# Will this change to a Trainium2 kernel pass its check?

The kernel runs 3 model parts in a row (pythia, gemma, granited) on the 8 cores of one Trainium2 chip. It is written with Tile and Bass and kept as a source tree under src/, which a build step joins into one file. The check builds it, runs it in the instruction-level simulator with the race detector on, and compares the outputs with a reference. The source before the change passes.

## The change

~~~diff
--- a/src/common/columns.py
+++ b/src/common/columns.py
@@ -3,37 +3,31 @@
 from src.common.order import run_script
 from src.common.sums import add_on_dve, add_on_pe
 class Columns:
-    def __init__(self, layer, window, plan, got, residual, output, late, stored_by_all):
-        self.L, self.window, self.plan, self.got, self.residual = layer, window, plan, got, residual
-        self.output, self.stored_by_all = output, stored_by_all
-        widths = [c for regions in plan for region in regions for c in region]
-        self.late = len(widths) - late
+    def __init__(self, layer, window, plan, got, residual, output, late, by_all):
+        self.L, self.window, self.got, self.residual, self.output = layer, window, got, residual, output
+        widths = [c for _, _, split in plan for c in split]
         self.pitch = 2 * CORES * max(widths)
         self.rooms = [max(widths[n::2]) for n in range(2)]
-        self.count, self.last = 0, []
+        self.chunks = []
+        for n, (i, f0, split) in enumerate(plan):
+            region = Region(self, i, f0, sum(split) * CORES, n >= len(plan) - by_all)
+            for k, c in enumerate(split):
+                count = len(self.chunks)
+                self.chunks.append(Chunk(region, count, sum(split[:k]), c, count >= len(widths) - late))
     @staticmethod
     def arrivals(plan):
-        return sum(1 + len(region) for regions in plan for region in regions)
-    def run_tile(self, i, script, matmuls, others):
-        chunks, f0 = [], 0
-        for split in self.plan[i]:
-            region = Region(self, i, f0, sum(split) * CORES)
-            for k, c in enumerate(split):
-                chunks.append(Chunk(region, self.count, sum(split[:k]), c, self.count >= self.late))
-                self.count += 1
-            f0 += region.width
-        of = lambda k: chunks[k : k + 1] if k >= 0 else self.last
+        return sum(1 + len(split) for _, _, split in plan)
+    def run(self, script, matmuls, others):
         run_script(script, {
-            "m": lambda k: [matmuls(chunk) for chunk in of(k)],
-            "s": lambda k: [chunk.scatter() for chunk in of(k)],
-            "r": lambda k: [chunk.reduce() for chunk in of(k)],
-            "g": lambda k: [chunk.region.gather() for chunk in of(k)],
+            "m": lambda k: matmuls(self.chunks[k]),
+            "s": lambda k: self.chunks[k].scatter(),
+            "r": lambda k: self.chunks[k].reduce(),
+            "g": lambda k: self.chunks[k].region.gather(),
             **others,
         })
-        self.last = chunks[-1:]
 class Region:
-    def __init__(self, columns, i, f0, width):
-        self.columns, self.i, self.f0, self.width = columns, i, f0, width
+    def __init__(self, columns, i, f0, width, by_all):
+        self.columns, self.i, self.f0, self.width, self.by_all = columns, i, f0, width, by_all
         self.c, self.slot = width // CORES, f0 // CORES
         self.got, self.every = columns.got[:, i, f0 : f0 + width], columns.output.tile[:, i, f0 : f0 + width]
         self.mine = None
@@ -41,19 +35,19 @@
         columns, c = self.columns, self.c
         columns.window.gather(self.every.rearrange("p (r c) -> p r c", c=c), self.mine[:, 0:c], GATHER)
         where = slice(self.i * P, (self.i + 1) * P), slice(self.f0, self.f0 + self.width)
-        by_all = self.i == len(columns.plan) - 1 and self.f0 >= columns.stored_by_all
-        columns.window.behind_arrival(columns.output.store(where, self.every, by_all))
+        columns.window.behind_arrival(columns.output.store(where, self.every, self.by_all))
 class Chunk:
     def __init__(self, region, n, at, c, late):
         self.region, self.n, self.at, self.c, self.late = region, n, at, c, late
         self.width = c * CORES
         self.got = region.got[:, at * CORES : at * CORES + self.width].rearrange("p (r c) -> p r c", c=c)
-    def of_weight(self, w, f, width):
+    def of_weight(self, w, first, f, width):
         r = self.region
+        f0 = r.f0 - first
         if self.c == r.c:
-            return w[:, r.f0 + f : r.f0 + f + width]
+            return w[:, f0 + f : f0 + f + width]
         ranks = slice(f // self.c, (f + width) // self.c)
-        return w[:, r.f0 : r.f0 + r.width].rearrange("p (r c) -> p r c", c=r.c)[:, ranks, self.at : self.at + self.c]
+        return w[:, f0 : f0 + r.width].rearrange("p (r c) -> p r c", c=r.c)[:, ranks, self.at : self.at + self.c]
     def place_part(self):
         columns = self.region.columns
         self.part = columns.L.place("part", [P, self.width], BF16, self.n % 3 * columns.pitch)
@@ -65,7 +59,7 @@
         r, columns, c = self.region, self.region.columns, self.c
         L, nc = columns.L, columns.L.nc
         if self.late:
-            total = L.bank("summed", (P, c), n=self.n % 8)[:]
+            total = L.bank("summed", (P, c), n=(self.n + 1) % 8)[:]
             add_on_pe(nc, total, [L.ident[:]] * CORES, self.got)
         else:
             scratch = L.small(f"scratch{self.n % 2}", [P, 4, columns.rooms[self.n % 2]], F32)[:, :, 0:c]
--- a/src/gemma/plan.py
+++ b/src/gemma/plan.py
@@ -15,7 +15,7 @@
     "tables": area(166.25, 3.25, "p_out", "g_late"),
     "x_rows": area(169.5, 2.25, "p_out", "g_late"),
     "sums": area(171.75, 2.75, "p_out", "r2e"),
-    "w_gu0": area(0, 27, "g_attn", "r0c"),
+    "w_gu0": area(0, 27, "p_outb", "r0c"),
     "recv_o": area(27, 18, "g_attn", "g_mid"),
     "part_o": area(45, 9, "g_attn", "g_mid"),
     "xT": area(57.5, 13.5, "g_attn", "g_k"),
--- a/src/gemma/stage_attention.py
+++ b/src/gemma/stage_attention.py
@@ -66,6 +66,5 @@
     L.qT = L.place("qT", [P, 2, NCH, TC], BF16)
     L.kT = L.place("kT", [P, 2, NCH, TC], BF16)
     L.kv_mine = L.place("kv_mine", [P, NCH, 2, TC], BF16)
-    L.loads.until("gate_up00")
     run_script(STEPS, {**TABLE, **others, "open_end": open_first}, L, nc=L.nc)
 
--- a/src/pythia/loads.py
+++ b/src/pythia/loads.py
@@ -2,6 +2,7 @@
 from src.common.stream import Load
 from src.common.weights import Weight, by_partition
 from src.pythia.config import D, FC, HW, K, KT, MIX_TILES, MT, NT, Q, V
+from src.pythia.plan import SPLIT
 HALVES = ((0, KT // 2), (KT // 2, KT))
 UP_CUTS = tuple((k, k + 4) for k in range(0, KT, 4))
 DOWN_CUTS = tuple((m, m + 2) for m in range(0, MT, 2))
@@ -39,9 +40,14 @@
         L.w_up.load(by_partition(L.ins["w_up"])),
     ]
 def late_loads(L):
-    w_o = L.tile("w_o", [P, 3, D], BF16, "w_o")
-    L.w_down = Weight(L, "w_down", D, DOWN_CUTS)
-    down = L.w_down.load(by_partition(L.ins["w_down"]))
-    moves = [(w_o[0 : r1 - r0, n, :], L.ins["w_o"][r0:r1, :]) for n, (r0, r1) in enumerate(MIX_TILES)]
-    return [Load("late", [w_o, *down.tiles], moves + down.moves)]
+    L.w_down, L.w_o = [], []
+    for half in range(2):
+        cols = slice(half * SPLIT, (half + 1) * SPLIT)
+        w_o = L.tile(f"w_o{half}", [P, 3, SPLIT], BF16, f"w_o{half}")
+        w_down = Weight(L, f"w_down{half}", SPLIT, DOWN_CUTS)
+        L.w_o.append(w_o)
+        L.w_down.append(w_down)
+        down = w_down.load(by_partition(L.ins["w_down"])[:, :, cols])
+        moves = [(w_o[0 : r1 - r0, n, :], L.ins["w_o"][r0:r1, cols]) for n, (r0, r1) in enumerate(MIX_TILES)]
+        yield Load(f"late{half}", [w_o, *down.tiles], moves + down.moves)
 
--- a/src/pythia/plan.py
+++ b/src/pythia/plan.py
@@ -15,17 +15,19 @@
     "prob": area(165, 8, "p_attn", "p_up"),
     "pt": area(173, 4, "p_attn", "p_up"),
     "qkt": area(177, 8, "p_norm", "p_up"),
-    "mixt": area(185, 3, "p_attn", "p_out"),
+    "mixt": area(185, 3, "p_attn", "p_outb"),
     "mix": area(188, 1.25, "p_attn", "p_up"),
     "tables": area(189.25, 3.75, "p_norm", "p_up"),
-    "small": area(193, 13.75, "p_norm", "p_out"),
-    "w_down": area(0, 50, "p_up", "p_out"),
-    "w_o": area(127.5, 15, "p_up", "p_out"),
-    "hid": area(142.5, 10, "p_up", "p_out"),
-    "xbs": area(50, 5, "p_out"),
-    "xs": area(55, 2.5, "p_out"),
-    "got": area(57.5, 20, "p_out"),
-    "part": area(174.5, 10.5, "p_out"),
+    "small": area(193, 13.75, "p_norm", "p_outb"),
+    "w_down0": area(0, 25, "p_up", "p_out"),
+    "w_o0": area(25, 7.5, "p_up", "p_out"),
+    "w_down1": area(32.5, 25, "p_up", "p_outb"),
+    "w_o1": area(127.5, 7.5, "p_up", "p_outb"),
+    "hid": area(142.5, 10, "p_up", "p_outb"),
+    "xbs": area(135, 5, "p_out", "p_outb"),
+    "xs": area(140, 2.5, "p_out", "p_outb"),
+    "got": area(57.5, 20, "p_out", "p_outb"),
+    "part": area(174.5, 7.5, "p_out", "p_outb"),
     "warming": banks(7, 1, "p_norm"),
     "vectors": banks(0, 1, "p_norm"),
     "angles": banks(4, 1, "p_norm"),
@@ -36,9 +38,11 @@
     "scores": banks(0, 8, "p_attn", "p_up"),
     "mixed": banks(0, 3, "p_attn", "p_up"),
     "up": banks(0, 2, "p_up"),
-    "summed": banks(0, 8, "p_out"),
+    "summed": banks(0, 8, "p_out", "p_outb"),
 }
 SCORES, MIXED = (0, 1, 4, 4), (0, 0, 2, 2)
-CHUNKS = (((224,), (96,)),) * (NT - 1) + (((96,), (112, 64), (32, 16)),)
-WINDOWS = {"out_window": Spec({"got": ("got", [P, NT, D])}, Columns.arrivals(CHUNKS))}
+SPLIT = D // 2
+REGIONS = [(i, 0, (160,)) for i in range(NT)] + [(i, SPLIT, (160,)) for i in range(NT - 1)]
+REGIONS += [(NT - 1, SPLIT, (96,)), (NT - 1, SPLIT + 768, (48, 16))]
+WINDOWS = {"out_window": Spec({"got": ("got", [P, NT, D])}, Columns.arrivals(REGIONS))}
 
--- a/src/pythia/stage_attention.py
+++ b/src/pythia/stage_attention.py
@@ -26,7 +26,7 @@
     run_script(BESIDE_QKV, {**TABLE, "n": mlp_norm}, L, bulk=qkv_woven(L))
 def run_up(L):
     L.copy = L.nc.vector.tensor_copy
-    L.stream.follow("pythia", late_loads(L)).until("late")
+    L.stream.follow("pythia", late_loads(L)).until("late1")
     alloc_hid(L)
     run_script(BESIDE_UP, TABLE, L, bulk=up_woven(L))
     up_alone(L)
--- a/src/pythia/stage_out.py
+++ b/src/pythia/stage_out.py
@@ -4,10 +4,10 @@
 from src.common.names import ALU, BF16, CORES, F32, P
 from src.common.pe import accumulate
 from src.pythia.config import D, HW, MIX_TILES, NT
-from src.pythia.plan import CHUNKS
-SCRIPT = "m0 s0 r-1 g-1 m1 s1 r0 g0"
-LAST_SCRIPT = (
-    "m0 s0 r-1 g-1 m1 s1 r0 g0 m2 s2 r1 m3 s3 m4 s4 tx00 tx01 xe00 xe01 r2 g2 tx02 xe02 k0 r3 v0 r4 g4 qa0"
+from src.pythia.plan import REGIONS, SPLIT
+SCRIPT = (
+    "m0 s0 gain m1 s1 r0 g0 m2 s2 r1 g1 m3 half s3 r2 g2 m4 s4 r3 g3 m5 s5 r4 g4 m6 s6 r5 g5 m7 s7 r6 g6 m8 s8 m9 s9 "
+    "tx00 tx01 xe00 xe01 r7 g7 tx02 xe02 k0 r8 v0 r9 g9 qa0"
 )
 def load_residual(L):
     nc, ins = L.nc, L.ins
@@ -18,35 +18,33 @@
     xbs = L.tile("xbs", [P, NT, HW], F32, "xbs")
     bias = L.small("bias_s", [P, HW], F32)
     for tiles in (slice(0, NT - 1), slice(NT - 1, NT)):
-        at = f0 = 0
-        for c in map(sum, CHUNKS[tiles][0]):
+        for _, f0, split in [region for region in REGIONS if region[0] == tiles.start]:
+            c, at = sum(split), f0 // CORES
             cols = bass.ds(pid * c + f0, c)
             L.stream.load(nc.sync, xs[:, tiles, at : at + c], x[:, tiles, cols])
             for n, name in enumerate(("b_o", "b_down")):
                 L.stream.load(nc.sync, bs[:, n, at : at + c], ins[name][cols].partition_broadcast(P))
-            at, f0 = at + c, f0 + c * CORES
         nc.gpsimd.tensor_tensor(out=bias[:], in0=bs[:, 0, :], in1=bs[:, 1, :], op=ALU.add)
         for t in range(NT)[tiles]:
             nc.gpsimd.tensor_tensor(out=xbs[:, t, :], in0=xs[:, t, :], in1=bias[:], op=ALU.add)
 def begin(L):
     L.y = Output.place(L, "y0", [P, NT, D])
     L.open_window("out_window", L.y.tile)
-    L.columns = Columns(L, L.out_window, CHUNKS, L.got, L.xbs, L.y, late=3, stored_by_all=768)
+    L.columns = Columns(L, L.out_window, REGIONS, L.got, L.xbs, L.y, late=3, by_all=2)
     L.next_bank = 2
-def run_tile(L, i, others):
-    L.columns.run_tile(i, SCRIPT if i < NT - 1 else LAST_SCRIPT, lambda chunk: chunk_matmuls(L, chunk), others)
+def run(L, others):
+    L.columns.run(SCRIPT, lambda chunk: chunk_matmuls(L, chunk), others)
 def chunk_matmuls(L, chunk):
-    tok = slice(chunk.region.i * P, (chunk.region.i + 1) * P)
-    part = chunk.place_part()
+    r = chunk.region
+    tok, half = slice(r.i * P, (r.i + 1) * P), r.f0 // SPLIT
+    part, w_o, w_down = chunk.place_part(), L.w_o[half], L.w_down[half]
     w = max(w for w in range(1, 513) if chunk.width % w == 0)
     for f in range(0, chunk.width, w):
         ps = L.bank("summed", (P, w), n=L.next_bank % 8)
         L.next_bank += 1
-        pairs = [
-            (L.mixt[0 : r1 - r0, j, tok], chunk.of_weight(L.w_o[0 : r1 - r0, j, :], f, w))
-            for j, (r0, r1) in enumerate(MIX_TILES)
-        ]
-        pairs += [(hid[:, m_, tok], chunk.of_weight(L.w_down[m], f, w)) for m, (hid, m_) in enumerate(L.hid)]
+        of = lambda rows: chunk.of_weight(rows, half * SPLIT, f, w)
+        pairs = [(L.mixt[0 : r1 - r0, j, tok], of(w_o[0 : r1 - r0, j, :])) for j, (r0, r1) in enumerate(MIX_TILES)]
+        pairs += [(hid[:, m_, tok], of(w_down[m])) for m, (hid, m_) in enumerate(L.hid)]
         accumulate(L.nc, ps[:], pairs)
         L.nc.scalar.copy(part[:, f : f + w], ps[:])
 
--- a/src/schedule.py
+++ b/src/schedule.py
@@ -9,15 +9,17 @@
 from src.pythia import stage_attention as pythia_attention
 from src.pythia import stage_norm as pythia_norm
 from src.pythia import stage_out as pythia_out
-from src.pythia.config import NT
 from src.pythia.plan import WINDOWS
-STAGES = "p_norm p_attn p_up p_out g_attn g_k g_o g_mid g_late g_d0 g_d1 g_d2 g_d3 g_rows".split()
+STAGES = "p_norm p_attn p_up p_out p_outb g_attn g_k g_o g_mid g_late g_d0 g_d1 g_d2 g_d3 g_rows".split()
 STAGES += [f"r{l}{part}" for l in range(3) for part in "abcde"]
 SHARED = {
     "consts": area(206.75, 1, "p_norm", "r2e"),
     "y0": area(77.5, 20, "p_out", "g_attn"),
     "y1": area(161.5, 4.5, "g_late", "r0a"),
 }
+def half(program, gemma):
+    program.arena.enter("p_outb")
+    gemma.loads.until("gate_up00")
 def run(program):
     enter = program.arena.enter
     pythia, gemma, granited = Layer(program, "pythia", WINDOWS), Gemma(program), Granited(program)
@@ -31,11 +33,9 @@
     gemma.load_early()
     pythia_out.begin(pythia)
     gemma.build_early()
-    first = gemma_attention.first_steps(gemma, pythia.y)
-    for i in range(NT):
-        pythia_out.run_tile(pythia, i, first)
-        if i == 0:
-            spread_gain_a(gemma)
+    pythia_out.run(pythia, {
+        **gemma_attention.first_steps(gemma, pythia.y), "gain": lambda: spread_gain_a(gemma), "half": lambda: half(program, gemma),
+    })
     enter("g_attn")
     gemma_attention.run(gemma, {"early": lambda L: granited.load_early()})
     enter("g_d0")
~~~

## Review

The change splits the output projection of pythia into two column halves and adds a stage p_outb. To start, which files does src/ hold, and where do the arena, the stages and the weights live?

~~~text
$ wc -l src/*
     1 src/NAME
   206 src/build.py
    90 src/common/arena.py
    10 src/common/attention.py
    77 src/common/columns.py
    28 src/common/consts.py
   106 src/common/exchange.py
    20 src/common/handover.py
    17 src/common/names.py
    41 src/common/norms.py
    25 src/common/order.py
    31 src/common/pe.py
    51 src/common/program.py
    21 src/common/relay.py
    38 src/common/rows.py
    73 src/common/stream.py
    12 src/common/sums.py
    21 src/common/weights.py
    53 src/gemma/attention.py
    28 src/gemma/config.py
    31 src/gemma/layer.py
    72 src/gemma/loads.py
    95 src/gemma/oproj.py
    88 src/gemma/plan.py
    65 src/gemma/qkv.py
    70 src/gemma/stage_attention.py
    73 src/gemma/stage_down.py
    40 src/gemma/stage_up.py
    27 src/gemma/tables.py
    72 src/granited/attend.py
    21 src/granited/config.py
    35 src/granited/layer.py
    41 src/granited/loads.py
    50 src/granited/mlp.py
    52 src/granited/plan.py
    76 src/granited/project.py
    46 src/granited/residual.py
    73 src/granited/stage_decoder.py
    76 src/granited/tables.py
    15 src/main.py
    69 src/pythia/attention.py
    32 src/pythia/config.py
    46 src/pythia/loads.py
    33 src/pythia/mlp.py
    52 src/pythia/norm.py
    43 src/pythia/plan.py
    24 src/pythia/qkv.py
    32 src/pythia/stage_attention.py
    90 src/pythia/stage_norm.py
    51 src/pythia/stage_out.py
    43 src/pythia/tables.py
    44 src/schedule.py
  2626 total
~~~

The listing showed src/common/arena.py with 90 lines and src/common/stream.py with 73. How does the arena place a tile, and what happens to the bytes when a stage is entered?

~~~text
$ cat -n src/common/arena.py | sed -n '1,80p'
1	from itertools import combinations
2	from typing import NamedTuple
3	import concourse.bass as bass
4	from src.common.names import F32, P, size_of
5	KB = 1024
6	SBUF_BYTES = 831 * 256
7	BANK = 2048
8	PSUM_BYTES = 8 * BANK
9	DMA_ALIGN = 256
10	class Area(NamedTuple):
11	    start: int
12	    size: int
13	    first: str
14	    last: str
15	    banks: bool = False
16	    def meets(self, other):
17	        return self.start < other.start + other.size and other.start < self.start + self.size
18	def area(start_kb, size_kb, first, last=None):
19	    return Area(int(start_kb * KB), int(size_kb * KB), first, last or first)
20	def banks(start, count, first, last=None):
21	    return Area(start * BANK, count * BANK, first, last or first, banks=True)
22	class Arena:
23	    def __init__(self, tc, stages, plans):
24	        self.tc, self.order = tc, {stage: n for n, stage in enumerate(stages)}
25	        self.areas = {(owner, name): a for owner, plan in plans.items() for name, a in plan.items()}
26	        self.now, self.stage = 0, stages[0]
27	        self.check()
28	    def check(self):
29	        for who, a in self.areas.items():
30	            assert a.start + a.size <= (PSUM_BYTES if a.banks else SBUF_BYTES), f"area {who} ends too high"
31	        sbuf = {who: a for who, a in self.areas.items() if not a.banks}
32	        for (x, a), (y, b) in combinations(sbuf.items(), 2):
33	            together = self.order[a.first] <= self.order[b.last] and self.order[b.first] <= self.order[a.last]
34	            assert not (together and a.meets(b)), (
35	                f"areas {x} and {y} are live together and share bytes; free then: "
36	                + str(self.free(max(a.first, b.first, key=self.order.get)))
37	            )
38	    def free(self, stage):
39	        n, at, gaps = self.order[stage], 0, []
40	        live = [a for a in self.areas.values() if not a.banks and self.order[a.first] <= n <= self.order[a.last]]
41	        for a in sorted(live) + [Area(SBUF_BYTES, 0, stage, stage)]:
42	            if a.start > at:
43	                gaps.append((at / KB, (a.start - at) / KB))
44	            at = max(at, a.start + a.size)
45	        return gaps
46	    def __enter__(self):
47	        self._sb = self.tc.tile_pool(name="arena", bufs=1)
48	        self._ps = self.tc.tile_pool(name="banks", bufs=1, space=bass.MemoryType.PSUM)
49	        self.sb, self.ps = self._sb.__enter__(), self._ps.__enter__()
50	        return self
51	    def __exit__(self, *args):
52	        self._ps.__exit__(*args)
53	        self._sb.__exit__(*args)
54	    def enter(self, stage):
55	        assert self.order[stage] >= self.now, stage
56	        self.now, self.stage = self.order[stage], stage
57	    def tile(self, owner, name, shape, dtype, at, bufs):
58	        a = self.areas[owner, name]
59	        assert self.order[a.first] <= self.now <= self.order[a.last], f"{owner}'s area {name} is not live"
60	        slot = -(-size_of(shape, dtype) // BANK) * BANK if a.banks else size_of(shape, dtype)
61	        assert at + bufs * slot <= a.size, f"{owner}'s area {name} is too small"
62	        place = f"{owner}_{name}_{at}"
63	        pool = self.ps if a.banks else self.sb
64	        return pool.tile(list(shape), dtype, name=place, tag=place, bufs=bufs, offset=a.start + at)
65	class Places:
66	    def __init__(self, arena, owner):
67	        self.arena, self.owner, self.shelves = arena, owner, {}
68	    def place(self, area, shape, dtype, at=0, bufs=1):
69	        assert at % 32 == 0, (area, at)
70	        return self.arena.tile(self.owner, area, shape, dtype, at, bufs)
71	    def bank(self, area, shape=(P, 512), dtype=F32, n=0):
72	        return self.arena.tile(self.owner, area, shape, dtype, n * BANK, 1)
73	    def ring(self, area, shape, dtype=F32):
74	        return self.arena.tile(self.owner, area, shape, dtype, 0, self.arena.areas[self.owner, area].size // BANK)
75	    def shelf(self, area):
76	        if area not in self.shelves:
77	            self.shelves[area] = Shelf(self, area)
78	        return self.shelves[area]
79	class Shelf:
80	    def __init__(self, places, area):
~~~

The listing showed src/common/stream.py, which the change reaches through follow and until. How do follow and until issue the loads, and what does the list of late_loads, a generator after the change, mean there?

~~~text
$ cat -n src/common/stream.py | sed -n '1,73p'
1	from collections import deque
2	from contextlib import contextmanager
3	from src.common.order import behind
4	LANES = 16
5	PACED = 8
6	class Load:
7	    def __init__(self, key, tiles, moves, pace=0):
8	        self.key, self.moves, self.pace = key, moves, pace
9	        self.tiles = tiles if isinstance(tiles, list) else [tiles]
10	class Stream:
11	    def __init__(self, tc):
12	        self.tc, self.nc = tc, tc.nc
13	        self.ring = deque(tc.alloc_semaphore(f"lane{n}") for n in range(LANES))
14	        self.seen = []
15	    def take(self, n):
16	        lanes = [self.ring[i] for i in range(n)]
17	        self.ring.rotate(-n)
18	        return lanes
19	    @contextmanager
20	    def section(self, name):
21	        done = {}
22	        with self.tc.tile_critical(name=name, done=done) as section:
23	            yield Section(self, done, section)
24	        self.seen.append(section)
25	    def follow(self, owner, loads):
26	        return LoadList(self, owner, loads)
27	    def load(self, queue, out, in_):
28	        self.seen.append(queue.dma_start(out=out, in_=in_).ins)
29	    def hold_section(self, section, inst, why):
30	        behind(self.tc, section, inst.ins, why)
31	class Section:
32	    def __init__(self, stream, done, critical):
33	        self.stream, self.done, self.critical = stream, done, critical
34	        self.count, self.paced, self.turn = {}, None, 0
35	    def issue(self, load):
36	        sp, last = self.stream.nc.sync, {}
37	        if load.pace:
38	            self.paced = self.paced or self.stream.take(PACED)
39	        else:
40	            (lane,) = self.stream.take(1)
41	            if lane in self.count:
42	                sp.wait_ge(lane, self.count[lane])
43	        for out, in_ in load.moves:
44	            if load.pace:
45	                lane = self.paced[self.turn % load.pace]
46	                self.turn += 1
47	            if load.pace and lane in self.count:
48	                sp.wait_ge(lane, self.count[lane])
49	            sp.dma_start(out=out, in_=in_).then_inc(lane, 16)
50	            self.count[lane] = last[lane] = self.count.get(lane, 0) + 16
51	        for lane, count in last.items():
52	            self.done.setdefault((lane, count), []).extend(load.tiles)
53	        return last
54	class LoadList:
55	    def __init__(self, stream, owner, loads):
56	        self.stream, self.owner, self.loads = stream, owner, iter(loads)
57	        self.tiles, self.sections = {}, 0
58	    def issue(self, name, loads):
59	        with self.stream.section(f"{self.owner}_{name}") as section:
60	            for load in loads:
61	                section.issue(load)
62	        self.tiles.update((load.key, load.tiles[0]) for load in loads)
63	        return section.critical
64	    def until(self, key):
65	        loads = []
66	        while not loads or loads[-1].key != key:
67	            loads.append(next(self.loads))
68	        return self.issue(key if isinstance(key, str) else "_".join(map(str, key)), loads)
69	    def some(self, n):
70	        self.sections += 1
71	        return self.issue(f"some{self.sections}", [next(self.loads) for _ in range(n)])
72	    def __getitem__(self, key):
73	        return self.tiles[key]
~~~

The listing showed src/gemma/plan.py with 88 lines; the change moves w_gu0 there to stage p_outb. Which areas of gemma and which bytes lie there in p_out and after?

~~~text
$ cat -n src/gemma/plan.py | sed -n '1,80p'
1	from src.common.arena import area, banks
2	from src.common.exchange import Spec
3	from src.common.names import CORES, P
4	from src.gemma.config import DS, NCH, TC
5	AREAS = {
6	    "w_k": area(97.5, 4.5, "p_out", "g_k"),
7	    "w_v": area(102, 4.5, "p_out", "g_k"),
8	    "w_q": area(106.5, 9, "p_out", "g_k"),
9	    "w_o": area(115.5, 9, "p_out", "g_mid"),
10	    "rotary": area(124.5, 2, "p_out", "g_mid"),
11	    "gain_row": area(152.5, 4.5, "p_out", "g_attn"),
12	    "gain_a": area(157, 4.5, "p_out", "g_k"),
13	    "kv_all": area(161.5, 4, "p_out", "g_o"),
14	    "mask": area(165.5, 0.75, "p_out", "g_o"),
15	    "tables": area(166.25, 3.25, "p_out", "g_late"),
16	    "x_rows": area(169.5, 2.25, "p_out", "g_late"),
17	    "sums": area(171.75, 2.75, "p_out", "r2e"),
18	    "w_gu0": area(0, 27, "g_attn", "r0c"),
19	    "recv_o": area(27, 18, "g_attn", "g_mid"),
20	    "part_o": area(45, 9, "g_attn", "g_mid"),
21	    "xT": area(57.5, 13.5, "g_attn", "g_k"),
22	    "qT": area(71, 2, "g_attn", "g_o"),
23	    "kT": area(73, 2, "g_attn", "g_o"),
24	    "kv_mine": area(75, 2, "g_attn", "g_o"),
25	    "h2T0": area(127.5, 4.5, "g_attn", "g_late"),
26	    "h2T": area(132, 13.5, "g_attn", "r1e"),
27	    "a_work": area(174.5, 14, "g_attn", "g_late"),
28	    "q_work": area(193, 4, "g_attn", "g_o"),
29	    "junk": area(147.5, 5, "g_attn"),
30	    "xT_first": area(188.5, 4.5, "p_out", "g_attn"),
31	    "small": area(198.5, 8.25, "g_attn", "r2e"),
32	    "w_gu1a": area(77.5, 13.5, "g_k", "r1c"),
33	    "w_gu1b": area(91, 13.5, "g_o", "r1c"),
34	    "w_gu2a": area(57.5, 13.5, "g_o", "r1e"),
35	    "w_gu2b": area(104.5, 10.5, "g_o", "r1e"),
36	    "w_gu2c": area(147.5, 3, "g_o", "r1e"),
37	    "act0": area(145.5, 1, "g_mid", "g_late"),
38	    "act1": area(145.5, 1.5, "g_rows", "r1e"),
39	    "hid0": area(54.25, 2.25, "g_mid", "g_d3"),
40	    "hid1": area(47.5, 6.75, "g_rows", "r2e"),
41	    "w_down00": area(150.5, 10.25, "g_o", "g_d0"),
42	    "w_down01": area(115.5, 10.25, "g_late", "g_d1"),
43	    "w_down02": area(27, 10.25, "g_late", "g_d2"),
44	    "w_down03": area(37.25, 10.25, "g_late", "g_d3"),
45	    "w_down10": area(77.5, 10.25, "r1d", "r2e"),
46	    "w_down11": area(57.5, 10.25, "r2a", "r2e"),
47	    "w_down12": area(104.5, 10.25, "r2a", "r2e"),
48	    "w_down13": area(132, 10.25, "r2a", "r2e"),
49	    "recv0": area(188.5, 4.5, "g_late", "r2e"),
50	    "recv1": area(87.75, 4.5, "r1d", "r2e"),
51	    "recv2": area(92.25, 4.5, "r1d", "r2e"),
52	    "recv3": area(96.75, 4.5, "r1d", "r2e"),
53	    "part": area(193, 4.5, "g_d0", "r2e"),
54	    "o_mine": area(174.5, 2.25, "g_d0", "r2e"),
55	    "work": area(176.75, 3.5, "g_d0", "r2e"),
56	    "rows2": area(142.25, 4.5, "r2c", "r2e"),
57	    "rows3": area(161.5, 4.5, "r2c", "r2e"),
58	    "acc": banks(0, 4, "p_out", "g_late"),
59	    "turned": banks(4, 2, "p_out", "g_late"),
60	    "short": banks(6, 2, "p_out", "g_late"),
61	    "acc_beside": banks(0, 2, "g_d0", "r2e"),
62	    "turned_beside": banks(2, 1, "g_d0", "r2e"),
63	    "short_beside": banks(3, 1, "g_d0", "r2e"),
64	}
65	GATE_UP = (
66	    ((0, 18, "w_gu0"),), ((0, 9, "w_gu1a"), (9, 18, "w_gu1b")),
67	    ((0, 9, "w_gu2a"), (9, 16, "w_gu2b"), (16, 18, "w_gu2c")),
68	)
69	SCRATCH = {
70	    "junk": {"junk": 1}, "q_work": {"by_cos": 1, "by_sin": 1, "rotated": 4},
71	    "a_work": {
72	        "s": 2, "prob": 2, "probT": 2, "mix_mine": 2, "yg": 2, "junk_y": 1, "h2": 1, "h2_left": 1, "x1t": 3,
73	        "neg_max": 3, "sums": 3, "inv": 3, "st": 4, "su": 4, "r1": 4, "r2": 4,
74	    },
75	}
76	WINDOWS = {
77	    "pair": Spec({
78	        "kv_all": ("kv_all", [P, NCH, 2, 2, TC]),
79	        "x_rows": ("x_rows", [P, NCH, DS]),
80	    }, arrivals=2 * NCH, counted=True),
~~~

The listing showed src/pythia/plan.py with 43 lines. Which areas and banks does pythia hold before the change, above all those that the diff leaves out?

~~~text
$ cat -n src/pythia/plan.py | sed -n '1,43p'
1	from src.common.arena import area, banks
2	from src.common.columns import Columns
3	from src.common.exchange import Spec
4	from src.common.names import P
5	from src.pythia.config import D, NT
6	AREAS = {
7	    "w_qkv": area(0, 37.5, "p_norm", "p_attn"),
8	    "ha": area(37.5, 20, "p_norm", "p_attn"),
9	    "w_up": area(57.5, 50, "p_norm", "p_up"),
10	    "hm": area(107.5, 20, "p_norm", "p_up"),
11	    "x": area(127.5, 20, "p_norm"),
12	    "xn": area(147.5, 10, "p_norm"),
13	    "qkv": area(157.5, 7.5, "p_norm", "p_up"),
14	    "rows": area(165, 7.5, "p_norm"),
15	    "prob": area(165, 8, "p_attn", "p_up"),
16	    "pt": area(173, 4, "p_attn", "p_up"),
17	    "qkt": area(177, 8, "p_norm", "p_up"),
18	    "mixt": area(185, 3, "p_attn", "p_out"),
19	    "mix": area(188, 1.25, "p_attn", "p_up"),
20	    "tables": area(189.25, 3.75, "p_norm", "p_up"),
21	    "small": area(193, 13.75, "p_norm", "p_out"),
22	    "w_down": area(0, 50, "p_up", "p_out"),
23	    "w_o": area(127.5, 15, "p_up", "p_out"),
24	    "hid": area(142.5, 10, "p_up", "p_out"),
25	    "xbs": area(50, 5, "p_out"),
26	    "xs": area(55, 2.5, "p_out"),
27	    "got": area(57.5, 20, "p_out"),
28	    "part": area(174.5, 10.5, "p_out"),
29	    "warming": banks(7, 1, "p_norm"),
30	    "vectors": banks(0, 1, "p_norm"),
31	    "angles": banks(4, 1, "p_norm"),
32	    "biases": banks(6, 2, "p_norm"),
33	    "x_turned": banks(4, 3, "p_norm"),
34	    "proj": banks(0, 8, "p_norm", "p_attn"),
35	    "turned": banks(3, 1, "p_norm", "p_up"),
36	    "scores": banks(0, 8, "p_attn", "p_up"),
37	    "mixed": banks(0, 3, "p_attn", "p_up"),
38	    "up": banks(0, 2, "p_up"),
39	    "summed": banks(0, 8, "p_out"),
40	}
41	SCORES, MIXED = (0, 1, 4, 4), (0, 0, 2, 2)
42	CHUNKS = (((224,), (96,)),) * (NT - 1) + (((96,), (112, 64), (32, 16)),)
43	WINDOWS = {"out_window": Spec({"got": ("got", [P, NT, D])}, Columns.arrivals(CHUNKS))}
~~~

The listing showed src/gemma/loads.py with 72 lines. Which loads stand before gate_up00 in the stream of gemma, and which areas do they need?

~~~text
$ cat -n src/gemma/loads.py | sed -n '1,72p'
1	from src.common.names import BF16, CORES, P
2	from src.common.stream import Load
3	from src.common.weights import Weight, by_partition, stacked
4	from src.gemma.config import D, DS, HD, JG, KD, MJ, NCH, NG, TC
5	from src.gemma.plan import GATE_UP
6	def gain_row(L):
7	    L.gain_row = L.place("gain_row", [1, D], BF16)
8	    return Load("gain_row", L.gain_row, [(L.gain_row[:], L.ins["g_a"][:].unsqueeze(0))])
9	def gains(L):
10	    L.gains_raw = L.shelf("tables").tile("gains_raw", [P, 3, DS], BF16)
11	    rows = [CORES, P // CORES, DS]
12	    return Load("gains", L.gains_raw, [
13	        (L.gains_raw[:, i, :], L.ins[name][:].rearrange("(b o f) -> b o f", b=CORES, o=1).to_broadcast(rows))
14	        for i, name in enumerate(("g_a2", "g_m", "g_m2"))
15	    ])
16	def rotary_tables(L, c):
17	    n, chunks = (1, slice(0, 1)) if c == 0 else (NCH - 1, slice(1, NCH))
18	    table = L.place("rotary", [P, 2, n, P], BF16, c * 512)
19	    L.rotary.append(table)
20	    return Load(f"rotary{c}", table, [
21	        (table[:, i], L.ins[name][:, :].rearrange("(c t) e -> t c e", t=TC)[:, chunks])
22	        for i, name in enumerate(("cos", "sin"))
23	    ])
24	def gate_up(L, g, n, pace):
25	    cols = JG * P
26	    first, end, where = GATE_UP[g][n]
27	    w = L.place(where, [P, end - first, 2, cols], BF16)
28	    L.w_gu.setdefault(g, {}).update((k, (w, k - first)) for k in range(first, end))
29	    srcs = [
30	        L.ins[name][:, g * cols : (g + 1) * cols].rearrange("(r f) c -> r f c", r=CORES)
31	        for name in ("w_gate", "w_up")
32	    ]
33	    moves = []
34	    for j in range(2):
35	        ks = [k for k in range(first, min(end, 2 * CORES)) if k % 2 == j]
36	        for part in (ks[0:5], ks[5:10]):
37	            moves += [
38	                (
39	                    w[:, part[0] - first : part[-1] - first + 1 : 2, m, :],
40	                    src[part[0] // 2 : part[-1] // 2 + 1, j * P : (j + 1) * P, :].rearrange("r p c -> p r c"),
41	                )
42	                for m, src in enumerate(srcs) if part
43	            ]
44	    for k in range(max(first, 2 * CORES), end):
45	        left = 2 * P + 16 * (k % 2)
46	        moves += [(w[:, k - first, m, :], src[:, left : left + 16, :]) for m, src in enumerate(srcs)]
47	    return Load(f"gate_up{g}{n}", w, moves, pace)
48	def w_down(L, late, n):
49	    w = L.w_down[late, n] = L.place(f"w_down{late}{n}", [P, MJ, 2 * DS], BF16)
50	    src = L.ins["w_down"][:, :].rearrange("(g p i) c -> g p i c", g=NG, i=JG)
51	    return Load(f"w_down{late}{n}", w, [
52	        (w[:, JG * g : JG * (g + 1), :], src[g][:, :, 2 * DS * n : 2 * DS * (n + 1)]) for g in range(NG)
53	    ], pace=6)
54	def all_loads(L):
55	    yield gain_row(L)
56	    L.w_k, L.w_v = (Weight(L, name, P, ((0, KD),)) for name in ("w_k", "w_v"))
57	    L.w_q = Weight(L, "w_q", HD, ((0, KD // 2), (KD // 2, KD)))
58	    L.w_o = Weight(L, "w_o", D, ((0, 1), (1, 2)))
59	    yield L.w_k.load(by_partition(L.ins["w_k"]))
60	    yield L.w_v.load(by_partition(L.ins["w_v"]))
61	    yield rotary_tables(L, 0)
62	    for half in range(2):
63	        yield L.w_q.load(by_partition(L.ins["w_q"]), half)
64	    yield rotary_tables(L, 1)
65	    yield L.w_o.load(stacked(L.ins["w_o"]))
66	    yield gains(L)
67	    for g, tiles in enumerate(GATE_UP):
68	        for n in range(len(tiles)):
69	            yield gate_up(L, g, n, pace=6)
70	    for late in range(2):
71	        for n in range(CORES // 2):
72	            yield w_down(L, late, n)
~~~

The static areas for p_outb do not clash in the printed plans: w_gu0 ends at 27 KB, w_down1 spans 32.5 to 57.5, got starts at 57.5. Hazards to settle: reuse of 0 to 27 KB, banks, part buffers, window counts, sync queue order. How does the window in src/common/exchange.py count arrivals?

~~~text
$ cat -n src/common/exchange.py | sed -n '1,80p'
1	from typing import NamedTuple
2	import concourse.bass as bass
3	from concourse.libnrt import PhysicalAddress, get_dma_mask_from_physical, logical_to_physical_core_id
4	from src.common.names import CORES, ENG, GROUP
5	from src.common.order import no_dep
6	GATHER = "R p f -> S p R f"
7	SCATTER = "R p S f -> S p R f"
8	RING = 64
9	IN_FLIGHT = 6
10	DMA_ENGINES = 16
11	class Spec(NamedTuple):
12	    buffers: dict
13	    arrivals: int
14	    counted: bool = False
15	    @property
16	    def slots(self):
17	        return self.arrivals + (IN_FLIGHT if self.counted else 0)
18	class Exchange:
19	    def __init__(self, tc):
20	        self.tc, self.nc = tc, tc.nc
21	        self.sent = []
22	        self.seen = []
23	        self.windows = 0
24	    def open(self, name, buffers, slots, counted=False):
25	        self.windows += 1
26	        return Window(self, name, buffers, slots, counted)
27	    def settle(self, left=0):
28	        while len(self.sent) > left:
29	            self.wait_sent(0)
30	    def settle_key(self, key):
31	        for i in reversed(range(len(self.sent))):
32	            if self.sent[i][4] == key:
33	                self.wait_sent(i)
34	    def wait_sent(self, i):
35	        window, slot, n, source, _ = self.sent.pop(i)
36	        window.cc.wait_inc(slot, n, acquire_for_writing=[source], block_collective=True)
37	        window.free_sent.append(slot)
38	class Window:
39	    def __init__(self, exchange, name, buffers, slots, counted):
40	        self.exchange, self.counted = exchange, counted
41	        every = [b[:] for b in buffers]
42	        sems = RING if exchange.windows == 1 else slots
43	        with exchange.tc.collective(replica_groups=GROUP, sems=sems, shared_outs=every, stream=name) as cc:
44	            cc.wait_entry_barrier(synchronizes=every)
45	        self.cc, self.free, self.free_sent = cc, list(cc.sems)[-slots:], []
46	    def slot(self):
47	        return self.free.pop(0)
48	    def sent_slot(self):
49	        if not self.counted:
50	            return None
51	        self.exchange.settle(IN_FLIGHT - 1)
52	        return self.free_sent.pop() if self.free_sent else self.slot()
53	    def gather(self, out, in_, pattern, key=None, **sizes):
54	        self._broadcast("repeat", out, in_, pattern, key, sizes)
55	    def scatter(self, out, in_, pattern, key=None, **sizes):
56	        self._broadcast("rearrange", out, in_, pattern, key, sizes)
57	    def _broadcast(self, form, out, in_, pattern, key, sizes):
58	        sent, recv = self.sent_slot(), self.slot()
59	        inc = self.cc.remote_dma_broadcast_einops(
60	            out, in_, remote_sem=recv, local_sem=sent, sizes=sizes or None, **{form: pattern}
61	        )
62	        self.exchange.seen.append(self.cc.wait_inc(recv, inc, acquire=[out]).ins)
63	        if self.counted:
64	            n = self.exchange.nc.gpsimd.remote_dma_broadcast_local_sem_inc
65	            self.exchange.sent.append((self, sent, n, in_, key))
66	        else:
67	            self.exchange.seen.append(self.cc.last_trigger.ins)
68	    def send(self, moves_of, engines, out, source, arrivals, key=None):
69	        sent, recv = self.sent_slot(), self.slot()
70	        ends = set()
71	        for arm in self.exchange.tc.SwitchCoreId([ENG.Pool], n=128):
72	            rank = arm.logical % CORES
73	            moves = moves_of(rank)
74	            self.cc.remote_dma_fused(transfers_to(arm, moves, recv.sem, engines), local_sem=sent)
75	            ends.add(len(moves) * engines)
76	            if arrivals(rank):
77	                self.cc.wait_inc(recv, arrivals(rank), acquire=[out])
78	        (end,) = ends
79	        self.exchange.sent.append((self, sent, end, source, key))
80	    def to_pair(self, halves, mine):
~~~

The slots of a window are the last of its semaphores, as many as its arrivals and 6 more if it is counted, and the first window takes 64; a window that is not counted passes no local semaphore. The change lowers arrivals from 20 to 19 (7 x 2 + 2 + 3). In src/gemma/layer.py, what do load_early and build_early issue, that is, how far does the load list stand when half runs?

~~~text
$ cat -n src/gemma/layer.py | sed -n '1,31p'
1	from src.common.names import BF16, F32
2	from src.common.program import Layer
3	from src.common.rows import RowLayout
4	from src.gemma.loads import all_loads
5	from src.gemma.plan import SCRATCH, WINDOWS
6	from src.gemma.tables import build_mask
7	class Gemma(Layer):
8	    def __init__(self, program):
9	        super().__init__(program, "gemma", WINDOWS)
10	        self.rotary, self.beside = [], ""
11	        for name in (
12	            "xT ps_x ps_kv ps_q rotated ps_rot ps_s s neg_max sums prob ps_p probT ps_o mix_mine ps_y "
13	            "part_o ps_sum yg st_mine total r1 r2 h2 h2_left ps_h ps_left x1t x1t_ready ps_u act w_gu w_down part ps_y2 y2"
14	        ).split():
15	            setattr(self, name, {})
16	    def scratch(self, tag, shape, dtype):
17	        ((area, bufs),) = ((area, tags[tag]) for area, tags in SCRATCH.items() if tag in tags)
18	        return self.shelf(area).tile(tag, shape, dtype, bufs)
19	    def acc(self, shape):
20	        return self.ring("acc" + self.beside, shape, F32)
21	    def turned(self, shape, dtype=BF16):
22	        return self.ring("turned" + self.beside, shape, dtype)
23	    def short(self, shape):
24	        return self.ring("short" + self.beside, shape, F32)
25	    def load_early(self):
26	        self.loads = self.stream.follow("gemma", all_loads(self))
27	        self.loads.until("gains")
28	    def build_early(self):
29	        self.open_window("pair")
30	        build_mask(self)
31	        self.layout = RowLayout(self.nc, self.shelf("sums"), self.shelf("tables"), self.ident)
~~~

load_early runs the list to gains, so gate_up00 is the next load in half. In the one script the gemma steps tx, xe, k, v and qa stand after m9 and s9, woven with r7, r8 and r9. In src/gemma/qkv.py, which tiles and banks do they take and what of y0 do they read?

~~~text
$ cat -n src/gemma/qkv.py | sed -n '1,65p'
1	from src.common.attention import rotate as turn
2	from src.common.names import ACTF, ALU, BF16, F32, P
3	from src.common.norms import inverse_root_pool, mean_plus_eps, square_sum
4	from src.common.pe import accumulate, transposes
5	from src.gemma.config import D, EPS, KD, TC
6	from src.gemma.tables import rotary
7	def step_sq(L, c):
8	    junk = L.scratch("junk", [P, D], BF16)
9	    square_sum(L.nc, junk[:], L.x.tile[:, c, 0:D], L.ss_x[:, c : c + 1])
10	def step_rs(L, c):
11	    mean_plus_eps(L.nc, L.r_x[:, c : c + 1], L.ss_x[:, c : c + 1], D, EPS)
12	def step_rp(L, c):
13	    r = L.r_x[:, c : c + 1]
14	    inverse_root_pool(L.nc, r, r, L.consts.columns[-0.5][:])
15	def step_tx(L, c, g):
16	    tp = L.ps_x[c, g] = L.turned([P, 6, TC])
17	    x = L.x.tile[:, c, 0:D].rearrange("t (p k) -> t k p", k=KD)
18	    transposes(L.nc, [(tp[:, i, :], x[:, 6 * g + i, :]) for i in range(6)], L.ident[:])
19	def step_xe(L, c, g):
20	    if c not in L.xT:
21	        L.xT[c] = L.place("xT", [P, KD, TC], BF16, bufs=3) if c else L.place("xT_first", [P, KD, TC], BF16)
22	    ks = slice(6 * g, 6 * g + 6)
23	    L.nc.vector.tensor_tensor(L.xT[c][:, ks, :], L.ps_x[c, g][:], L.gain_a[:, ks, :], ALU.mult)
24	def project(L, ps, c, w, first=0, end=KD):
25	    pairs = [(L.xT[c][:, k, :], w[k]) for k in range(first, end)]
26	    accumulate(L.nc, ps, pairs, start=(first == 0), stop=(end == KD))
27	def step_k(L, c):
28	    L.ps_kv[c] = L.acc([P, 2, P])
29	    project(L, L.ps_kv[c][:, 0, :], c, L.w_k)
30	def step_v(L, c):
31	    project(L, L.ps_kv[c][:, 1, :], c, L.w_v)
32	def step_kve(L, c):
33	    L.nc.scalar.activation(L.kv_mine[:, c], L.ps_kv[c][:], ACTF.Copy, scale=L.r_x[:, c : c + 1])
34	def step_kvx(L, c):
35	    halves = L.kv_all[:, c].rearrange("p h m f -> p h (m f)")
36	    L.pair.to_pair(halves, L.kv_mine[:, c].rearrange("p m f -> p (m f)"))
37	def rotate(L, c, who, multiply):
38	    by = []
39	    for i, tag in enumerate(("by_cos", "by_sin")):
40	        by.append(L.scratch(tag, [P, 2, P], F32))
41	        multiply(by[i][:], rotary(L, i, c).unsqueeze(1).to_broadcast([P, 2, P]))
42	    rot = L.rotated[who, c] = L.scratch("rotated", [P, 2, P], BF16)
43	    turn(L.nc, *([t[:, half] for half in range(2)] for t in (rot, *by)))
44	def step_rk(L, c):
45	    rotate(L, c, "k", lambda out, table: L.nc.vector.tensor_tensor(
46	        out, L.kv_all[:, c, :, 0, :], table, ALU.mult))
47	def step_qa(L, c):
48	    L.ps_q[c] = L.acc([P, 2, P])
49	    project(L, L.ps_q[c][:], c, L.w_q, end=KD // 2)
50	def step_q(L, c):
51	    project(L, L.ps_q[c][:], c, L.w_q, first=KD // 2)
52	def step_rq(L, c):
53	    rotate(L, c, "q", lambda out, table: L.nc.vector.scalar_tensor_tensor(
54	        out, L.ps_q[c][:], L.r_x[:, c : c + 1], table, ALU.mult, ALU.mult))
55	def transpose_rotated(L, c, who):
56	    tp = L.ps_rot[who, c] = L.turned([P, 2, TC])
57	    transposes(L.nc, [(tp[:, half, :], L.rotated[who, c][:, half, :]) for half in range(2)], L.ident[:])
58	def step_tk(L, c):
59	    transpose_rotated(L, c, "k")
60	def step_tq(L, c):
61	    transpose_rotated(L, c, "q")
62	def step_ke(L, c):
63	    L.nc.vector.tensor_copy(L.kT[:, :, c, :], L.ps_rot["k", c][:])
64	def step_qe(L, c):
65	    L.nc.scalar.copy(L.qT[:, :, c, :], L.ps_rot["q", c][:])
~~~

Pace 6 takes 8 of 16 lanes and uses 6, and late_loads takes one lane more than before, so gate_up00 meets the lane of late0. Which pages of docs/ state how sections with done share a semaphore?

~~~text
$ grep -rnE 'done=|done section|critical.*semaphore|semaphore.*critical' docs
(library or docs, not printed)
~~~

The grep pointed to docs/trainium-docs/programming-models/02-tile.md, lines 135 to 160: counts start at the entry of a section, so sections may share a semaphore. What must the kernel order itself there, and can the body still wait in the sync queue?

~~~text
$ cat -n docs/trainium-docs/programming-models/02-tile.md | sed -n '133,168p'
(library or docs, not printed)
~~~

By 02-tile.md line 157, when sections list the same semaphore in done=, the later one's increments are held back until the earlier one's count is reached, so the lane shared by late0 and gate_up00 is ordered. In the Tile page, what is said of pool tiles at fixed offsets that share bytes, on which the reuse of 0 to 27 KB and of the banks rests?

~~~text
$ grep -rnE 'offset=|overlapping offset|share bytes|shares bytes' docs/trainium-docs/programming-models/02-tile.md
(library or docs, not printed)
~~~

Page 02-tile.md line 48 says that a first write waits for the last use of tiles written earlier on its bytes, and stage_out.py keeps its banks in order. Tile's scheduler and pythia's mlp.py were not read. Does the changed kernel pass the check?

## Verdict

1. The change splits w_o and w_down by columns, runs ten chunks as one script and loads gate_up00 at half. Before, w_gu0 started in g_attn.
2. Bytes: w_down0 and w_o0 fill 0 to 32.5 KB and are read by chunks 0 to 3, traced before half. w_gu0 takes 0 to 27 KB; 02-tile.md line 48 makes its first write wait for their last use. w_down1 (32.5 to 57.5) ends where got starts; xbs, xs and hid follow w_o1 without overlap.
3. Part: the pitch is 2 x 8 x 160 = 2560 bytes, three fit 7.5 KB. As before, chunk n is placed after the reduce of n-3, whose part it reuses.
4. Counts: 7 x 2 + 2 + 3 = 19 arrivals match 10 scatters and 9 gathers.
5. Banks: chunks 0 to 6 take 28, so chunk 7 takes 6 and 7, chunk 8 takes 0, chunk 9 takes 1. The totals take (n+1) % 8 = 0, 1, 2. k0 takes bank 0 after r7. No total meets the live k0 tile.
6. Lanes: gate_up00 now meets the lane of late0; 02-tile.md line 157 orders that.
7. Queue: the sync body waits for chunk 3, which likely needs nothing behind it. This weighs most; no cycle was found. The scheduler's own order was not read and stays open.

Forecast: passes.

## The check

~~~text
tile_stack_pythia_gemma_granited.py: 50 modules, 2472 lines
Relative error of output 0 in the simulator: 3.907e-03
Relative error of output 1 in the simulator: 6.517e-03
Relative error of output 2 in the simulator: 7.707e-03
1 passed
~~~

## What the pass rests on

The check passed, which leaves open what its safety rests on. One candidate is the bank of the late totals, raised by one so that r8 between k0 and v0 misses bank 0. What does 02-tile.md say of a tile placed on the bytes of one that is used again later?

~~~text
$ cat -n docs/trainium-docs/programming-models/02-tile.md | sed -n '46,84p'
(library or docs, not printed)
~~~

Line 48 of 02-tile.md makes the first write of a tile wait for the last use of earlier tiles on its bytes; line 62 names a deadlock for a single instruction whose read tile and written tile share bytes. Does r8 on bank 0 wait on v0, which the script places after it?

Chunk 8 reduces at r8, between k0 and v0. k0 opens the first slot of the acc ring, bank 0, and v0 and kve0 use that same tile later. With (n + 1) % 8 the total of chunk 8 lies in bank 1. With n % 8 it lies in bank 0, so its first write by the tensor engine must wait for kve0, while v0 stands behind it on the same engine. Tile's scheduler should find that wait and refuse the kernel as a deadlock over tile slots.

~~~diff
--- a/src/common/columns.py
+++ b/src/common/columns.py
@@ -59,7 +59,7 @@
         r, columns, c = self.region, self.region.columns, self.c
         L, nc = columns.L, columns.L.nc
         if self.late:
-            total = L.bank("summed", (P, c), n=(self.n + 1) % 8)[:]
+            total = L.bank("summed", (P, c), n=self.n % 8)[:]
             add_on_pe(nc, total, [L.ident[:]] * CORES, self.got)
         else:
             scratch = L.small(f"scratch{self.n % 2}", [P, 4, columns.rooms[self.n % 2]], F32)[:, :, 0:c]
~~~

The build should stop in Tile's scheduler with a deadlock over tile slots: the total of chunk 8 in bank 0 likely waits for the k0 tile, which v0 and kve0 still use. The 8 cores should not run.

~~~text
tile_stack_pythia_gemma_granited.py: 50 modules, 2472 lines
E   concourse.bass_interp.DeadlockException: Deadlock detected!
E   Tile pythia_summed_0_2124 (needed by I-2125, InstMatmult from src/common/pe.py:8) is waiting for a slot of tag 'pythia_summed_0' (without tag= or offset=, a tile's tag is its name) of pool 'banks' (bufs=1); live tiles on the bytes of that tag's free slots: gemma_acc_0_2105.
E   If tiles on the same bytes must be live at the same time, give one of them other bytes, for example with offset= or a larger ring window.
Core 0 deadlocked waiting for tile slot pythia_summed_0_2124 (space=PSUM, bytes=262144, tag=Some("pythia_summed_0_banks_98")) in I-2125
(cores stuck: [0]; every core's waits and its program are in check.log)
1 failed
~~~

## Why

In src/common/columns.py the reduce step places the total of a late chunk in a "summed" bank. The change renumbers the late chunks to 7, 8 and 9, and (n + 1) % 8 puts their totals in banks 0, 1 and 2. Step r8 stands between k0 and v0, which both write the gemma acc tile in bank 0. With n % 8 the total of chunk 8 fell in bank 0, and Tile's scheduler stopped the build: pythia_summed_0 waited for its slot while gemma_acc_0 was live. The runs isolate this bank formula alone; for w_gu0 at half, the 19 arrivals and the shared lane there is only the pass of the whole kernel. In these runs, the total reduced between k0 and v0 held in bank 1 and failed in bank 0, under the live acc tile.

Read before the verdict: src/common/arena.py:1-80, src/common/stream.py:1-73, src/gemma/plan.py:1-80, src/pythia/plan.py:1-43, src/gemma/loads.py:1-72, src/common/exchange.py:1-80, src/gemma/layer.py:1-31, src/gemma/qkv.py:1-65, docs/trainium-docs/programming-models/02-tile.md:133-168.
